# Will this change to a Trainium2 kernel pass its check?

The kernel runs 3 model parts in a row (ditxl, bertb, codegen350) on the 8 cores of one Trainium2 chip. It is written with Tile and Bass and kept as a source tree under src/, which a build step joins into one file. The check builds it, runs it in the instruction-level simulator with the race detector on, and compares the outputs with a reference. The source before the change passes.

## The change

~~~diff
--- a/src/bertb/heads.py
+++ b/src/bertb/heads.py
@@ -4,7 +4,7 @@
 from src.ditxl.config import NT as N
 BASE = dict(pe=4 * N + 4, max=2 * N, row=4, exp=2 * N, pv=2, mix=4)
 O_BANKS = (6, 7)
-def run(k):
+def run(k, between):
     t, s, pe = k.t, k.s, k.pe
     a = attn.Heads(c.NT, c.E, c.AUG, c.SCALE, qkv.BANKS, O_BANKS, (t.b_qT0, t.b_qT1), (t.b_kT0, t.b_kT1), t.b_vA, t.b_pT, t.b_nmax, t.b_rec, t.b_mix, BASE)
     pe.wait_ge(s.bq_act, 2)
@@ -14,6 +14,7 @@
             qkv.turn_v(k)
             pe.wait_ge(s.bq_act, 4)
         attn.s_tile(k, a, 0, i), attn.maximum(k, a, 0, i)
+    between()
     attn.row(k, a, 0, 0)
     attn.second_half(k, a)
 
--- a/src/bertb/qkv.py
+++ b/src/bertb/qkv.py
@@ -33,7 +33,7 @@
     for i in range(3):
         w = c.WQKV + i
         pe.wait_ge(k.ring[w % RING], 16 * (w // RING + 1))
-    pe.wait_ge(s.rd_dve, 10)
+    pe.wait_ge(s.dn_dve, 9)
     for p in range(2):
         pe.wait_ge((s.x_hand0, s.x_hand1)[p], exchange.RECV)
         for i in range(3):
--- a/src/ditxl/config.py
+++ b/src/ditxl/config.py
@@ -11,5 +11,5 @@
 AUG = 96
 M1, M2 = 18, 36
 B_MOD, B_O, B_DOWN, B_V, B_UP, B_Q, B_K, ROWS = 0, 36, 45, 54, 63, 68, 70, 72
-WM1, X, WK, WO, WM2, XO, WUP, WDN, LOADS = 0, 2, 8, 9, 11, 13, 15, 16, 18
+X, WM1, WK, WO, WM2, XO, WUP, WDN = (0, 1, 4, 5, 6, 7), 2, 8, 9, 11, 13, 15, 16
 
--- a/src/ditxl/ln1.py
+++ b/src/ditxl/ln1.py
@@ -24,11 +24,11 @@
     act.wait_ge(s.ln_tp, j + 1)
     act.copy(out, slot).then_inc(s.ln_ev, 1)
 def ln1(k, first, total):
-    for j in range(4):
-        moments(k, j)
-        if j == 0:
-            first()
-    rstd(k, 0), rstd(k, 1)
+    moments(k, 0), moments(k, 1)
+    rstd(k, 0)
+    first()
+    moments(k, 2), moments(k, 3)
+    rstd(k, 1)
     scale(k, 0), scale(k, 1)
     moments(k, 4), moments(k, 5)
     for j in range(c.NT):
@@ -39,6 +39,5 @@
         empty(k, j)
         if j == 1:
             rstd(k, 2)
-        if j == 3:
-            total()
+    total()
 
--- a/src/ditxl/load.py
+++ b/src/ditxl/load.py
@@ -8,8 +8,8 @@
     act.dma_start(t.d_rows1[:], g("b_mod")[0 : 2 * c.D].rearrange("(n p) -> n p", p=128)).then_inc(k.s.rows_1, 16)
 def short_rows(k):
     t, g = k.t, lambda n: k.ins["ditxl_" + n].rearrange("(k p) n -> p k n", p=128)
-    for engine, x, i, n, sem in ((k.act, 2, 0, "q", k.s.w_q), (k.pool, 3, 2, "v", k.s.w_v)):
-        load = c.X + x
+    for engine, x, i, n, sem in ((k.act, 3, 0, "q", k.s.w_q), (k.pool, 5, 2, "v", k.s.w_v)):
+        load = c.X[x]
         engine.wait_ge(k.ring[load % RING], 16 * (load // RING + 1))
         engine.dma_start(t.d_wqkv[:, i], g("w_" + n)).then_inc(sem, 16)
 def rows(k):
@@ -29,8 +29,8 @@
 def first(k):
     t, g = k.t, lambda n: k.ins["ditxl_" + n]
     x, wm, one = g("x").rearrange("(p j) d -> p j d", j=c.NT), g("w_mod"), 128 * c.M1
-    issue(k, c.WM1, [(t.d_wm1[:], wm[0:128, :one]), (t.d_wm1b[:], wm[128:144, :one])])
-    issue(k, c.X, [(t.d_x[:, j, :], x[:, j, :]) for j in range(c.NT)])
+    tile = lambda j: (t.d_x[:, j, :], x[:, j, :])
+    issue(k, c.X[0], [tile(0), tile(1), (t.d_wm1[:], wm[0:128, :one]), (t.d_wm1b[:], wm[128:144, :one]), tile(2), tile(3), tile(4), tile(5)])
     issue(k, c.WK, [(t.d_wqkv[:, 1], g("w_k").rearrange("(k p) n -> p k n", p=128))])
 def second(k):
     t, g = k.t, lambda n: k.ins["ditxl_" + n]
--- a/src/ditxl/mod.py
+++ b/src/ditxl/mod.py
@@ -3,7 +3,7 @@
 from src.common.setup import IDENT
 from src.common.stream import RING
 from src.ditxl import config as c
-def silu(k, bank):
+def cond(k, bank):
     t, s = k.t, k.s
     k.pe.wait_ge(s.su_pool, IDENT)
     k.pe.wait_ge(s.rows_m, 32)
@@ -15,6 +15,8 @@
     k.act.activation(t.d_th[:], t.d_cc[:], ACT.Tanh, scale=0.5).then_inc(s.md_act, 1)
     k.dve.wait_ge(s.md_dve, 1)
     k.dve.tensor_scalar(t.d_half[:], t.d_cc[:], 0.5, None, ALU.mult).then_inc(s.md_dve, 1)
+def silu(k):
+    t, s = k.t, k.s
     k.dve.wait_ge(s.md_dve, 2)
     k.dve.wait_ge(s.md_act, 1)
     k.dve.scalar_tensor_tensor(t.d_silu[:], t.d_th[:], 1.0, t.d_half[:], ALU.add, ALU.mult).then_inc(s.md_dve, 1)
--- a/src/ditxl/oproj.py
+++ b/src/ditxl/oproj.py
@@ -54,8 +54,8 @@
     t, s = k.t, k.s
     for p in range(c.PIECES):
         k.pool.wait_ge(s.op_dve, DVE * u + 6 + 3 * p + 3)
-        if u or p:
-            k.pool.wait_ge(s.sent_h2, exchange.SENT * (3 * u + p))
+        if p and u == 0:
+            k.pool.wait_ge(s.sent_h2, exchange.SENT * p)
         f = slice(3 * p, 3 * p + 3)
         exchange.gather(k, (t.d_h2a0, t.d_h2a1)[u][:, :, f, :], t.d_h2[:, u, f, :], getattr(s, f"x_h2_{u}{p}"), "R p k l -> S p R k l", sent=s.sent_h2)
 
--- a/src/ditxl/stats.py
+++ b/src/ditxl/stats.py
@@ -4,7 +4,7 @@
 from src.ditxl import config as c
 def moments(k, j):
     t, s, dve = k.t, k.s, k.dve
-    i = c.X + j
+    i = c.X[j]
     dve.wait_ge(k.ring[i % RING], 16 * (i // RING + 1))
     for b in range(3):
         dve.bn_stats(t.d_st[:, j, b, :], t.d_x[:, j, 384 * b : 384 * b + 384]).then_inc(s.sd_st, 1)
--- a/src/schedule.py
+++ b/src/schedule.py
@@ -13,16 +13,19 @@
 from src.common.warm import warm
 from src.ditxl import columns, down, heads, ln1, load, mod, oproj, out, own, qkv, up
 BF, ACT = mybir.dt.bfloat16, mybir.ActivationFunctionType
+def first_vectors(k):
+    mod.silu(k)
+    load.short_rows(k)
+    columns.first_biases(k, 6)
+    mod.first(k, 7)
 def start(k):
     k.act.preload_act_table_set("exp_and_others")
     setup.constants(k)
     load.early(k)
     qkv.fixed(k)
-    mod.silu(k, 7)
+    mod.cond(k, 7)
     k.act.preload_act_table_set("natural_log_exp_and_others")
-    load.short_rows(k)
-    columns.first_biases(k, 6)
-    ln1.ln1(k, lambda: mod.first(k, 7), lambda: mod.first_total(k, 7))
+    ln1.ln1(k, lambda: first_vectors(k), lambda: mod.first_total(k, 7))
     mod.apply_first(k)
 def ditxl(k):
     heads.run(k, {1: lambda: mod.second_total(k, 4), 2: lambda: own.own_rows(k, 4), 3: lambda: bqkv.columns(k, 4)})
@@ -40,23 +43,19 @@
     oproj.ln2_end(k, 1)
     k.act.preload_act_table(ACT.Gelu_apprx_tanh)
     up.up(k, 2)
-    oproj.send_h2(k, 1)
+    bqkv.fixed(k)
     down.residual(k, 0)
     down.down(k, 0, 0, 6)
-    k.pe.wait_ge(k.s.up_act, 5)
-    up.late(k, 0, 1), up.gelu(k, 1, 0, 1)
+    oproj.send_h2(k, 1)
+    down.down(k, 0, 6, 9)
     down.total(k, 0, 0), bqkv.hand_over(k, 0)
-    down.down(k, 0, 6, 9)
     down.total(k, 0, 1), bqkv.hand_over(k, 1)
-    up.late(k, 1, 2), up.gelu(k, 1, 1, 2)
-    down.total(k, 0, 2)
-    up.late(k, 2, 3), up.gelu(k, 1, 2, 3)
+    for m in range(3):
+        up.late(k, m, m + 1), up.gelu(k, 1, m, m + 1)
     k.act.preload_act_table_set("natural_log_exp_and_others")
 def bertb(k):
-    bqkv.fixed(k)
-    boproj.residual(k)
     bqkv.products(k), bqkv.empty(k)
-    bheads.run(k)
+    bheads.run(k, lambda: (down.total(k, 0, 2), boproj.residual(k)))
     boproj.send_mix(k, 8)
     up.late(k, 3, 1)
     boproj.project(k)
--- a/src/stream_order.py
+++ b/src/stream_order.py
@@ -10,15 +10,15 @@
     b.rows(k)
     b.first(k)
     g.rows(k)
-    g.keys(k, 2), g.keys(k, 3), b.up(k, 0)
+    g.keys(k, 2), g.keys(k, 3)
     wait(s.x_mix0, RECV)
-    b.up(k, 1)
+    b.up(k, 0)
     wait(s.at_pv, 2)
     wait(s.x_h2_02, RECV)
-    b.up(k, 2), b.up(k, 3)
+    b.up(k, 1), b.up(k, 2)
     wait(s.x_hand1, RECV)
     wait(s.op_pe, 10)
-    b.down(k, 0), g.keys(k, 0), b.down(k, 1)
+    b.up(k, 3), b.down(k, 0), g.keys(k, 0), b.down(k, 1)
     wait(s.x_bmix, RECV)
     b.down(k, 2)
     wait(s.rd_pe, 3)
~~~

## Review

The diff moves residual and total calls in src/schedule.py and reorders loads. This first look reads src/schedule.py as it stands before the change. In what order do the phases issue instructions around start, ditxl and bertb?

~~~text
$ cat -n src/schedule.py | sed -n '1,80p'
1	from concourse import mybir
2	from src.bertb import ff, qkv as bqkv
3	from src.bertb import heads as bheads
4	from src.bertb import oproj as boproj
5	from src.bertb import out as bout
6	from src.codegen350 import ff as cff
7	from src.codegen350 import keys, rot, scores
8	from src.codegen350 import qkv as cqkv
9	from src import stream_order as stream
10	from src.codegen350.load import COUNTS
11	from src.plan import FIRST, LOADED, SECOND, SUM
12	from src.common import exchange, setup
13	from src.common.warm import warm
14	from src.ditxl import columns, down, heads, ln1, load, mod, oproj, out, own, qkv, up
15	BF, ACT = mybir.dt.bfloat16, mybir.ActivationFunctionType
16	def start(k):
17	    k.act.preload_act_table_set("exp_and_others")
18	    setup.constants(k)
19	    load.early(k)
20	    qkv.fixed(k)
21	    mod.silu(k, 7)
22	    k.act.preload_act_table_set("natural_log_exp_and_others")
23	    load.short_rows(k)
24	    columns.first_biases(k, 6)
25	    ln1.ln1(k, lambda: mod.first(k, 7), lambda: mod.first_total(k, 7))
26	    mod.apply_first(k)
27	def ditxl(k):
28	    heads.run(k, {1: lambda: mod.second_total(k, 4), 2: lambda: own.own_rows(k, 4), 3: lambda: bqkv.columns(k, 4)})
29	    oproj.send_mix(k)
30	    k.pe.wait_ge(k.s.bc_dve, 1)
31	    keys.turns(k, 0, (1, 2, 3))
32	    keys.turned(k, k.pe, 3)
33	    oproj.project(k, 0), oproj.ln2_start(k, 0), oproj.ln2_end(k, 0), oproj.send_h2(k, 0)
34	    oproj.project(k, 1)
35	    keys.turns(k, 3, (1, 2, 3))
36	    keys.turned(k, k.pe, 6)
37	    up.up(k, 0)
38	    oproj.ln2_start(k, 1)
39	    up.up(k, 1)
40	    oproj.ln2_end(k, 1)
41	    k.act.preload_act_table(ACT.Gelu_apprx_tanh)
42	    up.up(k, 2)
43	    oproj.send_h2(k, 1)
44	    down.residual(k, 0)
45	    down.down(k, 0, 0, 6)
46	    k.pe.wait_ge(k.s.up_act, 5)
47	    up.late(k, 0, 1), up.gelu(k, 1, 0, 1)
48	    down.total(k, 0, 0), bqkv.hand_over(k, 0)
49	    down.down(k, 0, 6, 9)
50	    down.total(k, 0, 1), bqkv.hand_over(k, 1)
51	    up.late(k, 1, 2), up.gelu(k, 1, 1, 2)
52	    down.total(k, 0, 2)
53	    up.late(k, 2, 3), up.gelu(k, 1, 2, 3)
54	    k.act.preload_act_table_set("natural_log_exp_and_others")
55	def bertb(k):
56	    bqkv.fixed(k)
57	    boproj.residual(k)
58	    bqkv.products(k), bqkv.empty(k)
59	    bheads.run(k)
60	    boproj.send_mix(k, 8)
61	    up.late(k, 3, 1)
62	    boproj.project(k)
63	    up.late(k, 4, 2)
64	    boproj.ln_start(k)
65	    k.pe.wait_ge(k.s.up_act, 8)
66	    keys.turns(k, 6, (3,))
67	    boproj.ln_end(k)
68	    k.act.preload_act_table(ACT.Gelu_apprx_tanh)
69	    up.gelu(k, 1, 3, 1), up.gelu(k, 1, 4, 2)
70	    keys.turned(k, k.pe, 7)
71	    ff.up(k), ff.residual(k)
72	    k.act.preload_act_table_set("natural_log_exp_and_others")
73	    keys.turns(k, 7, (6,))
74	    ff.down(k)
75	    rot.ranks(k), rot.masks(k)
76	    keys.turned(k, k.pe, 8)
77	    ff.ln_start(k)
78	    down.down(k, 1, 0, 2)
79	    ff.ln_end(k)
80	    down.down(k, 1, 2, 3)
~~~

In src/schedule.py, down.total(k, 0, 2) at line 52 comes before bqkv.products at 58 and bheads.run at 59; the diff moves it inside bheads.run and drops the wait on up_act at line 46. This look follows the down calls. Which banks, counts and engines do down.down, residual and total use?

~~~text
$ cat -n src/ditxl/down.py | sed -n '1,60p'
1	from src.common import exchange
2	from src.common.kernel import ALU
3	from src.common.stream import RING
4	from src.ditxl import config as c
5	BANKS = ((0, 4, 5), (1, 2, 3))
6	SUM_BANKS = ((6, 7, 6), (1, 2, 3))
7	def down(k, u, first, last_chunk):
8	    t, s, pe, dve = k.t, k.s, k.pe, k.dve
9	    if first == 0:
10	        if u == 0:
11	            for i in (c.WDN, c.WDN + 1):
12	                pe.wait_ge(k.ring[i % RING], 16 * (i // RING + 1))
13	            pe.wait_ge(s.op_act, 12)
14	        else:
15	            dve.wait_ge(s.sent_ff, 3 * exchange.SENT)
16	    for m in range(first, last_chunk):
17	        if m >= 3:
18	            pe.wait_ge(s.dn_dve, 9 * u + m - 2)
19	        ps = k.bank(BANKS[u][m % 3])[:, :384]
20	        for j, n in enumerate(c.CHUNKS):
21	            if m == 0:
22	                pe.wait_ge(s.up_act, 5 * u + j + 1)
23	            mm = pe.matmul(ps, t.d_wdn[:n, j, 128 * m : 128 * m + 128], t.d_hid[:n, j, :], start=j == 0, stop=j == 4)
24	        mm.then_inc(s.dn_pe, 1)
25	        dve.wait_ge(s.dn_pe, 9 * u + m + 1)
26	        dve.tensor_copy(t.d_part[:, :, m, :], ps.rearrange("p (s l) -> p s l", s=8)).then_inc(s.dn_dve, 1)
27	        if m % 3 == 2:
28	            p = m // 3
29	            k.pool.wait_ge(s.dn_dve, 9 * u + m + 1)
30	            f = slice(m - 2, m + 1)
31	            exchange.scatter(k, (t.d_pr0, t.d_pr1)[u][:, :, f, :], t.d_part[:, :, f, :], getattr(s, f"x_ff_{u}{p}"), "R p S m l -> S p R m l", s.sent_ff)
32	def residual(k, u):
33	    t, dve = k.t, k.dve
34	    dve.tensor_tensor(t.d_r[:, u], t.d_r[:, u], t.d_mbd[:].unsqueeze(2).to_broadcast([128, c.KC, c.L]), ALU.add).then_inc(k.s.rd_dve, 1)
35	def total(k, u, p):
36	    t, s, pe, dve = k.t, k.s, k.pe, k.dve
37	    ps = k.bank(SUM_BANKS[u][p])[:, : 3 * c.L]
38	    f = slice(3 * p, 3 * p + 3)
39	    pe.wait_ge(getattr(s, f"x_ff_{u}{p}"), exchange.RECV)
40	    if u == 0:
41	        pe.wait_ge(s.up_act, 5)
42	        if p == 2:
43	            pe.wait_ge(s.rd_dve, 4)
44	    else:
45	        pe.wait_ge(s.dn_dve, 18)
46	    for r in range(8):
47	        mm = pe.matmul(ps, t.ident[:], (t.d_pr0, t.d_pr1)[u][:, r, f, :], start=r == 0, stop=r == 7)
48	    mm.then_inc(s.rd_pe, 1)
49	    dve.wait_ge(s.rd_pe, 3 * u + p + 1)
50	    if p == 0:
51	        dve.wait_ge(s.rd_dve, 10 * u + 1)
52	    for m in range(3):
53	        j = 3 * p + m
54	        dve.scalar_tensor_tensor(t.d_y[:, u, j, :], ps[:, c.L * m : c.L * m + c.L], t.d_mod[:, 3, j : j + 1], t.d_r[:, u, j, :], ALU.mult, ALU.add).then_inc(s.rd_dve, 1)
~~~

The diff also moves late chunk 0 in src/schedule.py behind totals 0 and 1, and late chunk 2 ahead of total 2, which that file does not explain. This look follows the up calls of lines 47 to 53. Which banks do up.late and up.gelu use, and what do they wait for?

~~~text
$ cat -n src/ditxl/up.py | sed -n '1,60p'
1	from src.common import exchange
2	from src.common.kernel import ACT
3	from src.common.stream import RING
4	from src.ditxl import config as c
5	BANKS = (1, 2, 3, 6, 7)
6	def up(k, p):
7	    t, s, pe = k.t, k.s, k.pe
8	    if p == 0:
9	        pe.wait_ge(k.ring[c.WUP % RING], 16 * (c.WUP // RING + 1))
10	    pe.wait_ge(getattr(s, f"x_h2_0{p}"), exchange.RECV)
11	    for m, n in enumerate(c.CHUNKS):
12	        for j in range(3 * p, 3 * p + 3):
13	            last = pe.matmul(k.bank(BANKS[m])[:n, :384], t.d_wup[:, j, 128 * m : 128 * m + n], t.d_h2a0[:, :, j, :], start=j == 0, stop=j == c.KC - 1)
14	        if p == c.PIECES - 1:
15	            last.then_inc(s.up_pe, 1)
16	    if p == c.PIECES - 1:
17	        for m in range(5):
18	            gelu(k, 0, m, BANKS[m])
19	def gelu(k, u, m, bank):
20	    t, s, act, n = k.t, k.s, k.act, c.CHUNKS[m]
21	    act.wait_ge(s.up_pe, 5 * u + m + 1)
22	    act.activation(t.d_hid[:n, m, :], k.bank(bank)[:n, :384], ACT.Gelu_apprx_tanh, bias=t.d_cols[:n, c.B_UP + m : c.B_UP + m + 1]).then_inc(s.up_act, 1)
23	def late(k, m, bank):
24	    t, s, pe, n = k.t, k.s, k.pe, c.CHUNKS[m]
25	    if m == 0:
26	        for p in range(c.PIECES):
27	            pe.wait_ge(getattr(s, f"x_h2_1{p}"), exchange.RECV)
28	        k.act.wait_ge(s.dn_pe, 9)
29	    for j in range(c.KC):
30	        last = pe.matmul(k.bank(bank)[:n, :384], t.d_wup[:, j, 128 * m : 128 * m + n], t.d_h2a1[:, :, j, :], start=j == 0, stop=j == c.KC - 1)
31	    last.then_inc(s.up_pe, 1)
~~~

For unit 0, down.total uses bank 6 for pieces 0 and 2 and bank 7 for piece 1, and late chunk 0 waits on ACT for dn_pe 9; gelu writes d_hid. The diff replaces rd_dve 10 by dn_dve 9 in src/bertb/qkv.py. Which banks and tiles do products and hand_over use there, and what guards them?

~~~text
$ cat -n src/bertb/qkv.py | sed -n '1,80p'
1	from src.common import exchange
2	from src.common.kernel import ACT, ALU, BF
3	from src.common.stream import RING
4	from src.bertb import config as c
5	from src.bertb.load import ROW_DMAS
6	BANKS = (0, 4, 5)
7	def columns(k, bank):
8	    t, s, pe = k.t, k.s, k.pe
9	    pe.wait_ge(s.own_dve, 2)
10	    pe.wait_ge(s.rows_b, 16 * ROW_DMAS)
11	    for i in (c.BROWS, c.BROWS + 1):
12	        pe.wait_ge(k.ring[i % RING], 16 * (i // RING + 1))
13	    ps = k.bank(bank, dt=BF)[:, : c.ROWS]
14	    pe.transpose(ps, t.b_rows[:], t.ident[: c.ROWS, : c.ROWS]).then_inc(s.bc_pe, 1)
15	    k.dve.wait_ge(s.bc_pe, 1)
16	    k.dve.tensor_copy(t.b_cols[:], ps).then_inc(s.bc_dve, 1)
17	def fixed(k):
18	    t, s, dve = k.t, k.s, k.dve
19	    dve.wait_ge(s.op_act, 12)
20	    for v in (t.b_qT0, t.b_qT1, t.b_kT0, t.b_kT1):
21	        dve.memset(v[64:128, :], 0.0).then_inc(s.bf_dve, 1)
22	    dve.memset(t.b_vA[:, :, :, c.E : c.E + 1], 1.0).then_inc(s.bf_dve, 1)
23	    dve.wait_ge(s.bf_dve, 4)
24	    for v in (t.b_kT0, t.b_kT1):
25	        dve.memset(v[c.AUG : c.AUG + 1, :], 1.0).then_inc(s.bf_dve, 1)
26	def hand_over(k, p):
27	    t, s = k.t, k.s
28	    f = slice(3 * p, 3 * p + 3)
29	    k.pool.wait_ge(s.rd_dve, 1 + 3 * p + 3)
30	    exchange.gather(k, t.b_xa[:, :, f, :], t.d_y[:, 0, f, :], (s.x_hand0, s.x_hand1)[p], "R p k l -> S p R k l")
31	def products(k):
32	    t, s, pe = k.t, k.s, k.pe
33	    for i in range(3):
34	        w = c.WQKV + i
35	        pe.wait_ge(k.ring[w % RING], 16 * (w // RING + 1))
36	    pe.wait_ge(s.rd_dve, 10)
37	    for p in range(2):
38	        pe.wait_ge((s.x_hand0, s.x_hand1)[p], exchange.RECV)
39	        for i in range(3):
40	            ps = k.bank(BANKS[i])[:, : c.T]
41	            for j in range(3 * p, 3 * p + 3):
42	                last = pe.matmul(ps, t.b_wqkv[:, i, j, :], t.b_xa[:, :, j, :], start=j == 0, stop=j == c.KC - 1)
43	            if p == 1:
44	                last.then_inc(s.bq_pe, 1)
45	def empty(k):
46	    t, s, act, dve = k.t, k.s, k.act, k.dve
47	    order = lambda ps: ps.rearrange("p (s i b) -> p i s b", s=8, i=c.NT)
48	    into = lambda out: out.rearrange("p (i s b) -> p i s b", s=8, i=c.NT)
49	    ps = [k.bank(b)[:, : c.T] for b in BANKS]
50	    act.wait_ge(s.bc_dve, 1)
51	    act.wait_ge(s.bf_dve, 7)
52	    dve.wait_ge(s.bc_dve, 1)
53	    dve.wait_ge(s.bf_dve, 7)
54	    act.wait_ge(s.bq_pe, 1)
55	    dve.wait_ge(s.bq_pe, 2)
56	    for h in range(2):
57	        at = slice(64 * h, 64 * h + 64)
58	        act.activation(into((t.b_qT0, t.b_qT1)[h][:64, :]), order(ps[0][at]), ACT.Identity, bias=t.b_cols[:64, c.B_Q + h : c.B_Q + h + 1]).then_inc(s.bq_act, 1)
59	        dve.tensor_scalar(into((t.b_kT0, t.b_kT1)[h][:64, :]), order(ps[1][at]), t.b_cols[:64, c.B_K + h : c.B_K + h + 1], None, ALU.add).then_inc(s.bq_dve, 1)
60	    act.wait_ge(s.bq_pe, 3)
61	    act.copy(into(t.b_vT[:]), order(ps[2])).then_inc(s.bq_act, 1)
62	def turn_v(k):
63	    t, s, pe, act = k.t, k.s, k.pe, k.act
64	    pe.wait_ge(s.bq_act, 3)
65	    ps = k.bank(BANKS[2], dt=BF)[:, : c.T]
66	    for i in range(c.NT):
67	        last = pe.transpose(ps[:, 128 * i : 128 * i + 128], t.b_vT[:, 128 * i : 128 * i + 128], t.ident[:])
68	    last.then_inc(s.bq_pe, 1)
69	    act.wait_ge(s.bq_pe, 4)
70	    act.copy(t.b_vA[:, :, :, : c.E], ps.rearrange("p (i h e) -> p i h e", i=c.NT, h=2)).then_inc(s.bq_act, 1)
~~~

The diff also places down.total(k, 0, 2) between maximum and row in src/bertb/heads.py, whose O_BANKS are 6 and 7, the banks of SUM_BANKS[0] in src/ditxl/down.py. This look follows the attn calls of that hunk. What does the PE wait for before the first write of an output bank?

~~~text
$ cat -n src/common/attn.py | sed -n '20,99p'
20	        pe.wait_ge(s.at_exp, b["exp"] + i - 1)
21	    r = i if h == 0 else n + 1 + 2 * i
22	    ps = slot(k, a, r)
23	    for x, w in spans(a):
24	        last = pe.matmul(ps[:, x : x + w], a.qT[h][:, 128 * i : 128 * i + 128], a.kT[h][:, x : x + w], start=True, stop=True)
25	    last.then_inc(s.at_pe, 1)
26	def maximum(k, a, h, i):
27	    s, dve, n = k.s, k.dve, a.n
28	    r = i if h == 0 else n + 1 + 2 * i
29	    dve.wait_ge(s.at_pe, a.b["pe"] + seen(a, r))
30	    dve.reduce_max(a.nmax[:, h * n + i : h * n + i + 1], slot(k, a, r)[:, : 128 * n], axis=AX.X, negate=True).then_inc(s.at_max, 1)
31	def parts(a):
32	    return (0, 4, a.n) if a.n > 4 else (0, 0, a.n)
33	def row(k, a, h, p):
34	    s, pe, n, b = k.s, k.pe, a.n, a.b
35	    r = n if h == 0 else 3 * n + 1
36	    first, last = parts(a)[p : p + 2]
37	    if p == 0 and h == 0:
38	        pe.wait_ge(s.at_max, b["max"] + n - 2)
39	    elif p == 0:
40	        pe.wait_ge(s.at_exp, b["exp"] + n - 1)
41	    if first == last:
42	        return
43	    pe.wait_ge(s.at_max, b["max"] + n * h + last)
44	    ps = slot(k, a, r)
45	    for i in range(first, last):
46	        mm = pe.matmul(ps[a.aug : a.aug + 1, 128 * i : 128 * i + 128], a.nmax[:, h * n + i : h * n + i + 1], k.t.ident[:], start=True, stop=True)
47	    mm.then_inc(s.at_pe, 1)
48	def empty_row(k, a, h, p, engine):
49	    n = a.n
50	    r = n if h == 0 else 3 * n + 1
51	    first, last = (128 * x for x in parts(a)[p : p + 2])
52	    if first == last:
53	        return
54	    engine.wait_ge(k.s.at_pe, a.b["pe"] + seen(a, r) - 1 + (p == 1))
55	    out, ps = a.qT[h][a.aug : a.aug + 1, first:last], slot(k, a, r)[a.aug : a.aug + 1, first:last]
56	    done = engine.copy(out, ps) if engine is k.act else engine.tensor_copy(out, ps)
57	    done.then_inc(k.s.at_row, 1)
58	def seen(a, r):
59	    more = a.n > 4
60	    return r + 1 + more * ((r >= a.n) + (r >= 3 * a.n + 1))
61	def t_tile(k, a, h, i):
62	    s, pe, n, b = k.s, k.pe, a.n, a.b
63	    if i == 0:
64	        pe.wait_ge(s.at_row, b["row"] + (h + 1) * (1 + (n > 4)))
65	    if h == 0:
66	        pe.wait_ge(s.at_max, b["max"] + n + i)
67	    elif i == 1:
68	        pe.wait_ge(s.at_exp, b["exp"] + n)
69	    elif i >= 3:
70	        pe.wait_ge(s.at_exp, b["exp"] + n + i - 2)
71	    r = n + 2 + 2 * i if h == 0 else 3 * n + 2 + i
72	    ps = slot(k, a, r)
73	    for x, w in spans(a):
74	        last = pe.matmul(ps[:, x : x + w], a.kT[h][:, 128 * i : 128 * i + 128], a.qT[h][:, x : x + w], start=True, stop=True)
75	    last.then_inc(s.at_pe, 1)
76	def exp(k, a, h, i):
77	    s, act, n = k.s, k.act, a.n
78	    r = n + 2 + 2 * i if h == 0 else 3 * n + 2 + i
79	    act.wait_ge(s.at_pe, a.b["pe"] + seen(a, r))
80	    act.activation(a.pT[:, h, i, :], slot(k, a, r)[:, : 128 * n], ACT.Exp, scale=a.scale).then_inc(s.at_exp, 1)
81	def pv(k, a, h, i):
82	    s, pe, n = k.s, k.pe, a.n
83	    pe.wait_ge(s.at_exp, a.b["exp"] + h * n + i + 1)
84	    w = a.e + 1
85	    o = k.bank(a.o_banks[h])
86	    for j in range(n):
87	        last = pe.matmul(o[:, w * j : w * j + w], a.pT[:, h, i, 128 * j : 128 * j + 128], a.vA[:, i, h, :w], start=i == 0 and j == 0, stop=i == n - 1, skip_group_check=True)
88	    if i == n - 1:
89	        last.then_inc(s.at_pv, 1)
90	def finish(k, a, h):
91	    s, dve, n, w = k.s, k.dve, a.n, a.e + 1
92	    o = k.bank(a.o_banks[h])[:, : n * w].rearrange("p (j w) -> p j w", w=w)
93	    dve.wait_ge(s.at_pv, a.b["pv"] + h + 1)
94	    if h == 1:
95	        dve.wait_ge(s.at_mix, a.b["mix"] + 2)
96	    dve.reciprocal(a.rec[:], o[:, :, a.e : a.e + 1]).then_inc(s.at_mix, 1)
97	    dve.wait_ge(s.at_mix, a.b["mix"] + 2 * h + 1)
98	    dve.tensor_mul(a.mix[:, :, a.e * h : a.e * h + a.e], o[:, :, : a.e], a.rec[:].to_broadcast([128, n, a.e])).then_inc(s.at_mix, 1)
99	def second_half(k, a, late={}):
~~~

products and empty use BANKS 0, 4, 5, and pv writes o_banks after at_exp without a wait on rd_dve. The open point from attn.py is whether bank 6 is drained by down.total before pv. Where do slot and s_tile stand in lines 1 to 20?

~~~text
$ cat -n src/common/attn.py | sed -n '1,20p'
1	from src.common.kernel import ACT, ALU, AX
2	class Heads:
3	    def __init__(self, n, e, aug, scale, slots, o_banks, qT, kT, vA, pT, nmax, rec, mix, base):
4	        self.n, self.e, self.aug, self.scale, self.slots, self.o_banks = n, e, aug, scale, slots, o_banks
5	        self.qT, self.kT, self.vA, self.pT, self.nmax, self.rec, self.mix = qT, kT, vA, pT, nmax, rec, mix
6	        self.b = base
7	def slot(k, a, r):
8	    return k.bank(a.slots[r % 3], 2 if a.n > 4 else 1)
9	def spans(a):
10	    return [(x, min(512, 128 * a.n - x)) for x in range(0, 128 * a.n, 512)]
11	def s_tile(k, a, h, i):
12	    s, pe, n, b = k.s, k.pe, a.n, a.b
13	    if h == 0 and i >= 3:
14	        pe.wait_ge(s.at_max, b["max"] + i - 2)
15	    elif h == 1 and i == 0:
16	        pe.wait_ge(s.at_max, b["max"] + n - 1)
17	    elif h == 1 and i == 1:
18	        pe.wait_ge(s.at_row, b["row"] + 1 + (n > 4))
19	    elif h == 1:
20	        pe.wait_ge(s.at_exp, b["exp"] + i - 1)
~~~

The first look at src/common/attn.py stopped at line 99, the head of second_half. This one searches for its calls, and for the placement of tiles that down.total, down.residual and the early fixed touch, among them d_pr0, d_r, d_mbd, b_qT, b_kT and b_vA. Which spans do these tiles have, and which engine runs empty_row?

~~~text
$ grep -rnE 'empty_row\(|^        (s_tile|t_tile|pv|maximum|exp|row|finish)\(|^ +(for|if|else).*second|\bd_pr0\b|\bd_mbd\b|\bb_[qk]T[01]\b|\bb_vA\b|\bb_pT\b|\bd_r\b|\bd_part\b|\bd_th\b|\bd_half\b' src
src/ditxl/down.py:26:        dve.tensor_copy(t.d_part[:, :, m, :], ps.rearrange("p (s l) -> p s l", s=8)).then_inc(s.dn_dve, 1)
src/ditxl/down.py:31:            exchange.scatter(k, (t.d_pr0, t.d_pr1)[u][:, :, f, :], t.d_part[:, :, f, :], getattr(s, f"x_ff_{u}{p}"), "R p S m l -> S p R m l", s.sent_ff)
src/ditxl/down.py:34:    dve.tensor_tensor(t.d_r[:, u], t.d_r[:, u], t.d_mbd[:].unsqueeze(2).to_broadcast([128, c.KC, c.L]), ALU.add).then_inc(k.s.rd_dve, 1)
src/ditxl/down.py:47:        mm = pe.matmul(ps, t.ident[:], (t.d_pr0, t.d_pr1)[u][:, r, f, :], start=r == 0, stop=r == 7)
src/ditxl/down.py:54:        dve.scalar_tensor_tensor(t.d_y[:, u, j, :], ps[:, c.L * m : c.L * m + c.L], t.d_mod[:, 3, j : j + 1], t.d_r[:, u, j, :], ALU.mult, ALU.add).then_inc(s.rd_dve, 1)
src/ditxl/plan.py:11:        ("d_th", [128, 2], F32, "ln1", "ln1"), ("d_half", [128, 2], F32, "ln1", "ln1"), ("d_silu", [128, 2], BF, "ln1", "attn"),
src/ditxl/plan.py:15:        ("d_mod", [128, 4, KC], F32, "attn", "cattn"), ("d_mbo", col, F32, "attn", "oproj"), ("d_mbd", col, F32, "attn", "cattn"),
src/ditxl/plan.py:44:        ("d_h2", ch, BF, f, "upn"), ("d_out", [L, 2, D], BF, "upn", "cattn"), ("d_r", ch, F32, f, "cattn"), ("d_y", ch, BF, "dnc", "cattn"),
src/ditxl/plan.py:51:        ("d_h2a0", every, BF, "oproj", "upn"), ("d_pr0", every, BF, "oproj", "upn"), ("d_h2a1", every, BF, "oproj", "boproj"),
src/ditxl/plan.py:52:        ("d_hid", [128, 5, 384], BF, "upc", "cqkv"), ("d_part", every, BF, "dnc", "cattn"), ("d_pr1", every, BF, "oproj", "cattn"),
src/ditxl/mod.py:15:    k.act.activation(t.d_th[:], t.d_cc[:], ACT.Tanh, scale=0.5).then_inc(s.md_act, 1)
src/ditxl/mod.py:17:    k.dve.tensor_scalar(t.d_half[:], t.d_cc[:], 0.5, None, ALU.mult).then_inc(s.md_dve, 1)
src/ditxl/mod.py:20:    k.dve.scalar_tensor_tensor(t.d_silu[:], t.d_th[:], 1.0, t.d_half[:], ALU.add, ALU.mult).then_inc(s.md_dve, 1)
src/ditxl/mod.py:94:    dve.tensor_mul(t.d_mbd[:], t.d_mod[:, 3, :], b[:, c.B_DOWN : c.B_DOWN + 9]).then_inc(s.md_dve, 1)
src/ditxl/heads.py:39:    attn.empty_row(k, a, 0, 0, k.act)
src/ditxl/oproj.py:41:            last = dve.scalar_tensor_tensor(t.d_r[:, u, f, :], out[:, c.L * m : c.L * m + c.L], t.d_mod[:, 0, f : f + 1], t.d_xb[:, u, f, :], ALU.mult, ALU.add)
src/ditxl/oproj.py:46:    return Norm(t.d_r[:, u], t.d_rb[:, u], t.d_c[:, u], t.d_sq[:, u], t.d_rstd[:, u], t.d_t[:, u], t.eps6[:], c.D, STATS[u], (s.op_pe, s.op_dve, s.op_act), base)
src/common/attn.py:48:def empty_row(k, a, h, p, engine):
src/common/attn.py:102:    empty_row(k, a, 0, 1, k.act)
src/common/attn.py:104:        s_tile(k, a, 1, i)
src/common/attn.py:105:        maximum(k, a, 1, i)
src/common/attn.py:106:        t_tile(k, a, 0, i)
src/common/attn.py:107:        exp(k, a, 0, i)
src/common/attn.py:111:    empty_row(k, a, 1, 0, k.dve)
src/common/attn.py:114:    empty_row(k, a, 1, 1, k.dve)
src/common/attn.py:116:        t_tile(k, a, 1, i)
src/common/attn.py:117:        exp(k, a, 1, i)
src/bertb/plan.py:11:        ("b_wqkv", [128, 3, KC, 128], BF, "load", "bqkv"), ("b_wo", [128, KC, D], BF, "load", "boproj"), ("b_pT", [128, 2, NT, T], BF, "battn", "battn"),
src/bertb/plan.py:28:        ("b_vT", [128, T], BF, "bqkv", "bqkv"), ("b_vA", [128, NT, 2, E + 1], BF, "upc", "battn"),
src/bertb/qkv.py:20:    for v in (t.b_qT0, t.b_qT1, t.b_kT0, t.b_kT1):
src/bertb/qkv.py:22:    dve.memset(t.b_vA[:, :, :, c.E : c.E + 1], 1.0).then_inc(s.bf_dve, 1)
src/bertb/qkv.py:24:    for v in (t.b_kT0, t.b_kT1):
src/bertb/qkv.py:58:        act.activation(into((t.b_qT0, t.b_qT1)[h][:64, :]), order(ps[0][at]), ACT.Identity, bias=t.b_cols[:64, c.B_Q + h : c.B_Q + h + 1]).then_inc(s.bq_act, 1)
src/bertb/qkv.py:59:        dve.tensor_scalar(into((t.b_kT0, t.b_kT1)[h][:64, :]), order(ps[1][at]), t.b_cols[:64, c.B_K + h : c.B_K + h + 1], None, ALU.add).then_inc(s.bq_dve, 1)
src/bertb/qkv.py:70:    act.copy(t.b_vA[:, :, :, : c.E], ps.rearrange("p (i h e) -> p i h e", i=c.NT, h=2)).then_inc(s.bq_act, 1)
src/bertb/heads.py:9:    a = attn.Heads(c.NT, c.E, c.AUG, c.SCALE, qkv.BANKS, O_BANKS, (t.b_qT0, t.b_qT1), (t.b_kT0, t.b_kT1), t.b_vA, t.b_pT, t.b_nmax, t.b_rec, t.b_mix, BASE)
~~~

In attn.py exp(0, i) follows t_tile(0, i) at lines 106 to 107. src/ditxl/plan.py line 51 gives d_pr0 the span oproj to upn, while the late total now reads it after products. This look reads that plan. Where are d_pr0 and the tiles around it placed, and what follows them?

~~~text
$ cat -n src/ditxl/plan.py | sed -n '1,75p'
1	from concourse import mybir
2	from src.common.arena import run
3	from src.ditxl.config import D, E, KC, L, M1, M2, NT, ROWS, T
4	BF, F32 = mybir.dt.bfloat16, mybir.dt.float32
5	def columns(at):
6	    col = [128, KC]
7	    return run(
8	        at,
9	        ("d_rows", [ROWS, 128], BF, "load", "ln1"), ("d_cols", [128, ROWS], F32, "ln1", "cattn"), ("d_bm", [128, M2], F32, "ln1", "attn"),
10	        ("d_rows1", [M1, 128], BF, "load", "ln1"), ("d_b1", [128, M1], F32, "ln1", "ln1"), ("d_cond", [2, 128], BF, "load", "ln1"), ("d_cc", [128, 2], F32, "ln1", "ln1"),
11	        ("d_th", [128, 2], F32, "ln1", "ln1"), ("d_half", [128, 2], F32, "ln1", "ln1"), ("d_silu", [128, 2], BF, "ln1", "attn"),
12	        ("d_m1", [128, M1], F32, "ln1", "ln1"), ("d_m1r", [M1, 128], F32, "ln1", "ln1"),
13	        ("d_sh1", col, F32, "ln1", "qkv"), ("d_sc1", col, F32, "ln1", "qkv"),
14	        ("d_m2", [128, M2], F32, "qkv", "attn"), ("d_m2r", [M2, 128], F32, "qkv", "attn"),
15	        ("d_mod", [128, 4, KC], F32, "attn", "cattn"), ("d_mbo", col, F32, "attn", "oproj"), ("d_mbd", col, F32, "attn", "cattn"),
16	        ("d_st", [128, NT, 3, 6], F32, "ln1", "ln1"), ("d_mv", [128, NT, 2], F32, "ln1", "ln1"), ("d_rs", [128, NT], F32, "ln1", "ln1"),
17	        ("d_nmax", [128, 2 * NT], BF, "attn", "attn"), ("d_rec", [128, NT, 1], F32, "attn", "attn"),
18	    )
19	def early(at):
20	    x, at = run(at, ("d_x", [128, NT, D], BF, "load", "ln1"), ("d_xh", [128, 3, D], BF, "ln1", "ln1"))
21	    p, _ = run(x[0][3], ("d_pT", [128, 2, NT, T], BF, "attn", "attn"))
22	    qk, _ = run(x[0][3], ("d_qk", [128, NT, 288], BF, "qkv", "qkv"))
23	    xt, at = run(at, ("d_xT", [128, KC, T], BF, "ln1", "ln1"), ("d_wm1", [128, 128 * M1], BF, "load", "ln1"), ("d_wm1b", [16, 128 * M1], BF, "load", "ln1"))
24	    w, _ = run(xt[0][3], ("d_wm2", [128, 128 * M2], BF, "qkv", "attn"), ("d_wm2b", [16, 128 * M2], BF, "qkv", "attn"))
25	    rest, at = run(
26	        at,
27	        ("d_hT", [128, KC, T], BF, "ln1", "qkv"), ("d_wqkv", [128, 3, KC, 144], BF, "load", "qkv"),
28	        *((f"d_{n}T{h}", [128, T], BF, "load", "attn") for n in "qk" for h in range(2)), ("d_vA", [128, NT, 2, E + 1], BF, "load", "attn"),
29	    )
30	    return x + p + qk + xt + w + rest, at
31	def middle(at):
32	    return run(at, ("d_wo", [128, KC, D], BF, "load", "oproj"), ("d_wup", [128, KC, 576], BF, "load", "boproj"), ("d_wdn", [128, 5, D], BF, "load", "cqkv"))
33	def rows(at):
34	    ch, f = [128, 2, KC, L], "oproj"
35	    first, mid = run(
36	        at,
37	        ("d_mix", [128, NT, 144], BF, "attn", "attn"), ("d_mr", [L, 2, 8, 144], BF, "load", f), ("d_xo", [2 * L, D], BF, "load", f),
38	        ("d_xb", ch, F32, "attn", f), ("d_mT", ch, BF, f, f), ("d_rb", ch, BF, f, f), ("d_c", ch, BF, f, f),
39	        ("d_sq", ch, BF, f, f), ("d_rstd", [128, 2, L], F32, f, f), ("d_t", ch, BF, f, f),
40	    )
41	    blocks, _ = run(mid, ("d_m1a", [M1, 8, 128], F32, "load", "ln1"), ("d_m2a", [M2, 8, 128], F32, "load", "attn"))
42	    last, end = run(
43	        mid,
44	        ("d_h2", ch, BF, f, "upn"), ("d_out", [L, 2, D], BF, "upn", "cattn"), ("d_r", ch, F32, f, "cattn"), ("d_y", ch, BF, "dnc", "cattn"),
45	    )
46	    return first + blocks + last, end
47	def ff(at):
48	    every = [128, 8, KC, L]
49	    return run(
50	        at,
51	        ("d_h2a0", every, BF, "oproj", "upn"), ("d_pr0", every, BF, "oproj", "upn"), ("d_h2a1", every, BF, "oproj", "boproj"),
52	        ("d_hid", [128, 5, 384], BF, "upc", "cqkv"), ("d_part", every, BF, "dnc", "cattn"), ("d_pr1", every, BF, "oproj", "cattn"),
53	    )
~~~

The Ditxl plan lists spans by phase name, and the last grep shows b_vT, b_vA and b_pT in src/bertb/plan.py. This look reads that plan. Which tiles have a span that starts at bqkv or battn?

~~~text
$ cat -n src/bertb/plan.py | sed -n '1,60p'
1	from concourse import mybir
2	from src.common.arena import run
3	from src.bertb.config import D, E, FF, HC, KC, L, NT, ROWS, T
4	BF, F32 = mybir.dt.bfloat16, mybir.dt.float32
5	def columns(at):
6	    return run(at, ("b_rows", [ROWS, 128], BF, "load", "qkv"), ("b_cols", [128, ROWS], F32, "qkv", "cout"), ("b_up", [HC, 128], BF, "load", "bup"))
7	UP, DN = [128, KC, 768], [128, 6, D]
8	def first(at):
9	    return run(
10	        at,
11	        ("b_wqkv", [128, 3, KC, 128], BF, "load", "bqkv"), ("b_wo", [128, KC, D], BF, "load", "boproj"), ("b_pT", [128, 2, NT, T], BF, "battn", "battn"),
12	        ("b_wup0", UP, BF, "load", "bup"), ("b_wup1", UP, BF, "load", "bup"),
13	    )
14	def ff(at):
15	    return run(at, ("b_wup2", UP, BF, "oproj", "bup"), ("b_wup3", UP, BF, "oproj", "bup"), ("b_wdn0", DN, BF, "oproj", "bdn"))
16	def over_round0(at):
17	    return run(at, ("b_wdn3", DN, BF, "bqkv", "bdn"))
18	def over_wo(at):
19	    return run(at, ("b_wdn1", DN, BF, "upc", "bdn"), ("b_wdn2", DN, BF, "upc", "bdn"), ("b_out", [L, D], BF, "bout", "bout"))
20	def over_up(at):
21	    return run(at, ("b_hid", [128, HC, L], BF, "bup", "bdn"), ("b_x1b", [128, KC, L], F32, "bup", "bdn"))
22	def acts(at):
23	    ch = [128, KC, L]
24	    return run(
25	        at,
26	        ("b_xa", [128, 8, KC, L], BF, "upc", "bqkv"),
27	        *((f"b_{n}{h}", [128, T], BF, "upc", "battn") for n in ("qT", "kT") for h in range(2)),
28	        ("b_vT", [128, T], BF, "bqkv", "bqkv"), ("b_vA", [128, NT, 2, E + 1], BF, "upc", "battn"),
29	        ("b_nmax", [128, 2 * NT], BF, "battn", "battn"), ("b_rec", [128, NT, 1], F32, "battn", "battn"),
30	        ("b_mix", [128, NT, 128], BF, "battn", "battn"), ("b_mr", [L, 8, 128], BF, "upc", "boproj"), ("b_mT", ch, BF, "boproj", "boproj"),
31	        ("b_xb", ch, F32, "bqkv", "boproj"), ("b_r", ch, F32, "boproj", "bdn"), ("b_rb", ch, BF, "boproj", "bdn"), ("b_c", ch, BF, "boproj", "bdn"),
32	        ("b_sq", ch, BF, "boproj", "bdn"), ("b_rstd", [128, L], F32, "boproj", "bdn"), ("b_t", ch, BF, "boproj", "bdn"),
33	        ("b_x1", ch, BF, "boproj", "bdn"), ("b_y", ch, BF, "bdn", "bout"),
34	    )
~~~

The grep pointed at src/common/attn.py lines 102 to 117, which lie in second_half, whose body was not fully printed. This look reads it from line 99. Does pv(0, 0), which writes bank 6, stand behind a DVE result that comes after down.total(k, 0, 2)?

~~~text
$ cat -n src/common/attn.py | sed -n '99,130p'
99	def second_half(k, a, late={}):
100	    n = a.n
101	    row(k, a, 0, 1)
102	    empty_row(k, a, 0, 1, k.act)
103	    for i in range(n):
104	        s_tile(k, a, 1, i)
105	        maximum(k, a, 1, i)
106	        t_tile(k, a, 0, i)
107	        exp(k, a, 0, i)
108	        if i:
109	            pv(k, a, 0, i - 1)
110	    row(k, a, 1, 0)
111	    empty_row(k, a, 1, 0, k.dve)
112	    pv(k, a, 0, n - 1)
113	    row(k, a, 1, 1)
114	    empty_row(k, a, 1, 1, k.dve)
115	    for i in range(n):
116	        t_tile(k, a, 1, i)
117	        exp(k, a, 1, i)
118	        if i:
119	            pv(k, a, 1, i - 1)
120	        else:
121	            finish(k, a, 0)
122	        late.get(i, lambda: None)()
123	    pv(k, a, 1, n - 1)
124	    finish(k, a, 1)
~~~

Lines 103 to 109 of src/common/attn.py put pv(0, 0) behind t_tile(0, 1), which waits at line 66 for a maximum issued on DVE after the total. The plan of bertb places b_wdn3 in over_round0. Where are acts and over_round0 placed, who waits on rd_dve, rd_pe or sent_h2, who reads X or LOADS, and how is b_xb written?

~~~text
$ grep -rnE 's\.sent_h2|\bLOADS\b|\b[a-z]\.X\b|rd_dve, |rd_pe, |b_xb|\bacts\(|over_round0|over_wo|RING =|(d|ditxl)\.(rows|ff|early|middle|columns)\(' src
src/ditxl/down.py:34:    dve.tensor_tensor(t.d_r[:, u], t.d_r[:, u], t.d_mbd[:].unsqueeze(2).to_broadcast([128, c.KC, c.L]), ALU.add).then_inc(k.s.rd_dve, 1)
src/ditxl/down.py:43:            pe.wait_ge(s.rd_dve, 4)
src/ditxl/down.py:48:    mm.then_inc(s.rd_pe, 1)
src/ditxl/down.py:49:    dve.wait_ge(s.rd_pe, 3 * u + p + 1)
src/ditxl/down.py:51:        dve.wait_ge(s.rd_dve, 10 * u + 1)
src/ditxl/down.py:54:        dve.scalar_tensor_tensor(t.d_y[:, u, j, :], ps[:, c.L * m : c.L * m + c.L], t.d_mod[:, 3, j : j + 1], t.d_r[:, u, j, :], ALU.mult, ALU.add).then_inc(s.rd_dve, 1)
src/ditxl/stats.py:7:    i = c.X + j
src/ditxl/config.py:14:WM1, X, WK, WO, WM2, XO, WUP, WDN, LOADS = 0, 2, 8, 9, 11, 13, 15, 16, 18
src/ditxl/load.py:12:        load = c.X + x
src/ditxl/load.py:33:    issue(k, c.X, [(t.d_x[:, j, :], x[:, j, :]) for j in range(c.NT)])
src/ditxl/out.py:7:    pe.wait_ge(s.rd_dve, 10 * u + 10)
src/ditxl/oproj.py:58:            k.pool.wait_ge(s.sent_h2, exchange.SENT * (3 * u + p))
src/ditxl/oproj.py:60:        exchange.gather(k, (t.d_h2a0, t.d_h2a1)[u][:, :, f, :], t.d_h2[:, u, f, :], getattr(s, f"x_h2_{u}{p}"), "R p k l -> S p R k l", sent=s.sent_h2)
src/schedule.py:19:    load.early(k)
src/schedule.py:149:        k.pool.wait_ge(s.sent_h2, 6 * exchange.SENT)
src/common/stream.py:1:RING = 8
src/plan.py:12:D_COLS, at = d.columns(at)
src/plan.py:15:EARLY, MIDDLE_AT = d.early(EARLY_AT)
src/plan.py:16:D_FF, b_ff_at = d.ff(EARLY_AT)
src/plan.py:19:B_ROUND0, round0_end = b.over_round0(EARLY_AT)
src/plan.py:23:MIDDLE, ROWS_AT = d.middle(MIDDLE_AT)
src/plan.py:25:B_OVER_WO, over_wo_end = b.over_wo(MIDDLE_AT)
src/plan.py:31:ROWS, FIRST_AT = d.rows(ROWS_AT)
src/plan.py:32:B_ACTS, acts_end = b.acts(ROWS_AT)
src/plan.py:35:C_ACTS, c_acts_end = c.acts(FIRST_AT + 13824)
src/plan.py:41:assert received_end <= EARLY_AT + 2 * 6912 and k0_end <= MIDDLE_AT and weights_end <= k0_at and over_wo_end <= ff_at and k1_end <= ff_at + 10368
src/stream_order.py:8:    d.rows(k)
src/stream_order.py:24:    wait(s.rd_pe, 3)
src/bertb/plan.py:16:def over_round0(at):
src/bertb/plan.py:18:def over_wo(at):
src/bertb/plan.py:22:def acts(at):
src/bertb/plan.py:31:        ("b_xb", ch, F32, "bqkv", "boproj"), ("b_r", ch, F32, "boproj", "bdn"), ("b_rb", ch, BF, "boproj", "bdn"), ("b_c", ch, BF, "boproj", "bdn"),
src/bertb/qkv.py:29:    k.pool.wait_ge(s.rd_dve, 1 + 3 * p + 3)
src/bertb/qkv.py:36:    pe.wait_ge(s.rd_dve, 10)
src/bertb/oproj.py:9:    dve.wait_ge(s.rd_dve, 7)
src/bertb/oproj.py:11:    dve.tensor_tensor(t.b_xb[:], t.d_y[:, 0, : c.KC, :], t.b_cols[:, c.B_O : c.B_O + 6].unsqueeze(2).to_broadcast([128, c.KC, c.L]), ALU.add).then_inc(s.bo_dve, 1)
src/bertb/oproj.py:35:        dve.tensor_tensor(t.b_r[:, f, :], out.rearrange("p (f l) -> p f l", l=c.L), t.b_xb[:, f, :], ALU.add).then_inc(s.bo_dve, 1)
src/codegen350/plan.py:26:def acts(at):
~~~

The grep shows b_xb waits on rd_dve 7, stream_order.py line 24 waits on rd_pe 3 before a late load, acts lies over rows, and LOADS has no reader. Over_round0 lies at EARLY_AT over d_ff. For the start hunks: which statistics counts does rstd wait for, and which banks does mod use?

~~~text
$ grep -rnE 's\.(sd_|ln_)|d_xh|d_m1r|d_m1\[|BANKS =|slot|def (moments|rstd|scale|turn|first|first_total|total|first_biases)\(|bank\(bank|WM1' src/ditxl
src/ditxl/down.py:5:BANKS = ((0, 4, 5), (1, 2, 3))
src/ditxl/down.py:6:SUM_BANKS = ((6, 7, 6), (1, 2, 3))
src/ditxl/down.py:35:def total(k, u, p):
src/ditxl/stats.py:5:def moments(k, j):
src/ditxl/stats.py:10:        dve.bn_stats(t.d_st[:, j, b, :], t.d_x[:, j, 384 * b : 384 * b + 384]).then_inc(s.sd_st, 1)
src/ditxl/stats.py:11:    dve.wait_ge(s.sd_st, 3 * j + 3)
src/ditxl/stats.py:12:    dve.bn_aggr(t.d_mv[:, j, :], t.d_st[:, j, :, :]).then_inc(s.sd_ag, 1)
src/ditxl/stats.py:13:def rstd(k, p):
src/ditxl/stats.py:18:    act.wait_ge(s.sd_ag, 2 * p + 2)
src/ditxl/stats.py:19:    act.activation(out, t.d_mv[:, 2 * p : 2 * p + 2, 1], ACT.Ln, bias=t.eps6[:]).then_inc(s.sd_act, 1)
src/ditxl/stats.py:20:    act.wait_ge(s.sd_act, 2 * p + 1)
src/ditxl/stats.py:21:    act.activation(out, out, ACT.Exp, scale=-0.5).then_inc(s.sd_act, 1)
src/ditxl/config.py:14:WM1, X, WK, WO, WM2, XO, WUP, WDN, LOADS = 0, 2, 8, 9, 11, 13, 15, 16, 18
src/ditxl/plan.py:12:        ("d_m1", [128, M1], F32, "ln1", "ln1"), ("d_m1r", [M1, 128], F32, "ln1", "ln1"),
src/ditxl/plan.py:20:    x, at = run(at, ("d_x", [128, NT, D], BF, "load", "ln1"), ("d_xh", [128, 3, D], BF, "ln1", "ln1"))
src/ditxl/columns.py:4:def first_biases(k, bank):
src/ditxl/columns.py:7:    ps = k.bank(bank, dt=BF)[:, : c.M1]
src/ditxl/columns.py:15:    ps = k.bank(bank, dt=BF)[:, : c.ROWS]
src/ditxl/mod.py:10:    ps = k.bank(bank, dt=BF)[:, :2]
src/ditxl/mod.py:43:def total(k, bank, n, every, sem, dve_at):
src/ditxl/mod.py:48:        last = pe.matmul(k.bank(bank)[:, :n], every[:, r, :], t.ident_f[:n, :n], start=r == 0, stop=r == 7)
src/ditxl/mod.py:50:def first(k, bank):
src/ditxl/mod.py:51:    t, ps = k.t, k.bank(bank)
src/ditxl/mod.py:52:    sums(k, ps, t.d_wm1, range(c.M1), c.WM1)
src/ditxl/mod.py:53:    rest(k, ps, t.d_wm1b, c.M1, c.WM1 + 1, t.d_m1, 1)
src/ditxl/mod.py:54:    rows(k, ps, c.M1, t.d_m1, t.d_m1r, 1, 3)
src/ditxl/mod.py:55:    exchange.gather(k, t.d_m1a[:], t.d_m1r[:], k.s.x_m1, "R b f -> S b R f")
src/ditxl/mod.py:56:def first_total(k, bank):
src/ditxl/mod.py:59:    ps = k.bank(bank)
src/ditxl/mod.py:67:    dve.wait_ge(s.ln_ev, c.NT)
src/ditxl/mod.py:69:    act.wait_ge(s.ln_ev, c.NT)
src/ditxl/mod.py:77:    sums(k, k.bank(bank), k.t.d_wm2, range(c.M2), c.WM2)
src/ditxl/mod.py:79:    rest(k, k.bank(bank), k.t.d_wm2b, c.M2, c.WM2 + 1, k.t.d_m2, 4)
src/ditxl/mod.py:82:    rows(k, k.bank(bank), c.M2, t.d_m2, t.d_m2r, 4, 7)
src/ditxl/mod.py:91:    dve.tensor_add(t.d_mod[:].rearrange("p m f -> p (m f)"), k.bank(bank)[:, : c.M2], t.d_bm[:]).then_inc(s.md_dve, 1)
src/ditxl/own.py:9:    ps = k.bank(bank, dt=BF)[:, : c.KC * 2 * c.L].rearrange("p (f h l) -> p f h l", h=2, l=c.L)
src/ditxl/up.py:5:BANKS = (1, 2, 3, 6, 7)
src/ditxl/up.py:22:    act.activation(t.d_hid[:n, m, :], k.bank(bank)[:n, :384], ACT.Gelu_apprx_tanh, bias=t.d_cols[:n, c.B_UP + m : c.B_UP + m + 1]).then_inc(s.up_act, 1)
src/ditxl/up.py:30:        last = pe.matmul(k.bank(bank)[:n, :384], t.d_wup[:, j, 128 * m : 128 * m + n], t.d_h2a1[:, :, j, :], start=j == 0, stop=j == c.KC - 1)
src/ditxl/load.py:29:def first(k):
(56 lines in all)
~~~

The last result showed that rstd waits for two aggregates per pair at src/ditxl/stats.py line 18, and that first and its sums take their bank as an argument; it did not show the slots of ln1 or lines 56 to 70 of mod.py in full. Those stay open with low weight. Does the check of the changed kernel agree with a pass?

## Verdict

1. The diff delays down.total(k, 0, 2) into bertb heads, replaces rd_dve 10 by dn_dve 9 before products, moves bqkv.fixed earlier, and reorders loads and ln1.
2. Products write banks 0, 4, 5 (qkv.py 6); the unit 0 down chunks use those banks and their copies raise dn_dve (down.py 5, 26). Count 9 covers them.
3. Bank 6 weighs most. Formerly rd_dve 10 guarded it. Now pv(0, 0) follows t_tile(0, 1), which waits for the maximum(1, 0) count (attn.py 66, 103-109); that maximum stands on DVE behind the late total. Total 2 itself waits for rd_dve 4 (down.py 43).
4. d_pr0 is still read late. b_wdn3 overlies that region at EARLY_AT, but its stream wait is rd_pe 3, which the late total raises. Acts lie at ROWS_AT, apart from it.
5. boproj.residual waits for rd_dve 7 and stays behind the total on DVE, so d_y is ready.
6. Late up chunks: gelu overwrites d_hid only behind ACT's wait for dn_pe 9 (up.py 28). The total's up_act 5 wait precedes late on PE.
7. send_h2 waits count only earlier gathers; the schedule.py 149 wait for six remains.
8. Loads: X maps tiles to 0, 1, 4 to 7 and WM1 to 2, 3; rstd waits for its pair (stats.py 18). LOADS has no other reader.
9. Open: ln1 slots, stream issue, exchange queue limits and the DVE completion rule were not read. They likely hold.

Forecast: passes.

## The check

~~~text
tile_stack_ditxl_bertb_codegen350.py: 43 modules, 1815 lines
Relative error of output 0 in the simulator: 2.491e-03
Relative error of output 1 in the simulator: 5.698e-03
Relative error of output 2 in the simulator: 7.306e-03
1 passed
~~~

## What the pass rests on

The check passed with three relative errors below 1e-2, in agreement with the answer; it does not show why. In heads.py of bertb the late total stands before row and second_half, which together with the at_max wait of t_tile(0, 1) places its reads of bank 6 ahead of pv(0, 0). Does the check fail once the callback stands after second_half?

The order of between() before second_half guards bank 6. The total writes that bank on PE and DVE empties it before maximum(1, 0), for which t_tile(0, 1) and so pv(0, 0) wait. After second_half the total on PE would wait for up_act 5 and rd_dve 4, both long reached, and for x_ff_02. The DVE reads of bank 6 in finish(k, a, 0) are issued after the last DVE result that PE awaits in that half, empty_row(1, 1), so nothing orders them before the matmul of the total. A data race on bank 6 should be reported.

~~~diff
--- a/src/bertb/heads.py
+++ b/src/bertb/heads.py
@@ -14,7 +14,7 @@
             qkv.turn_v(k)
             pe.wait_ge(s.bq_act, 4)
         attn.s_tile(k, a, 0, i), attn.maximum(k, a, 0, i)
-    between()
     attn.row(k, a, 0, 0)
     attn.second_half(k, a)
+    between()
 
~~~

The run should fail with a RaceCondition on PSUM bank 6 between the PE matmul of down.total(k, 0, 2) and the DVE reads of finish for head 0.

~~~text
tile_stack_ditxl_bertb_codegen350.py: 43 modules, 1815 lines
E   concourse.bass_interp.WorkerRaceCondition: Worker process crashed during simulation: 1 (exit code 1), 2 (exit code 1), 3 (exit code 1), 4 (exit code 1), 5 (exit code 1), 6 (exit code 1), 7 (exit code 1), 8 (exit code 1)
E   Worker 1 raised bass_rust.PsumBankConflict: PSUM bank conflict (core 0): PE WRITE(banks) and the earlier DVE READ(banks) both use PSUM bank 6, partitions 0-31, and nothing orders them: the earlier instruction is DVE instruction #157 and engine PE is only synchronized with DVE instructions through #155. Two engines may not access one 2048-byte PSUM bank within the same 32-partition quadrant at the same time, reads included and whether or not their bytes overlap (here partitions 0-127 on DVE and 0-127 on PE): the bank is one single-ported RAM per partition and the hardware does not arbitrate. On trn2 the NEFF runs to completion and NRT reports TRAINIUM_NC_ERROR_TYPE_PSUM_COLLISION (NRT_EXEC_COMPLETED_WITH_ERR, code 1004), a colliding read can return corrupted data and a colliding Activation or DVE write is mostly dropped; measured for every pairing of a PE write, an Activation read or write and a DVE read or write in one block, clean across quadrants and across banks. Order the two with a semaphore wait, or put them on different banks. (neuron-cc's scheduler fences such pairs, in a
E   Prior Instruction I-3093 : DVE TensorTensor wait:S[at_mix]>=5 out=[dt.bfloat16@timed_kernel/b_mix_205_set:[[384, 128], [128, 3], [1, 64]]] in=[dt.float32@banks_set+3072:[[4096, 128], [65, 3], [1, 64]], dt.float32@timed_kernel/b_rec_204_set:[[3, 128], [1, 3], [0, 64]]] op=AluOpType.mult  update:S[at_mix]++1 layer=timed_kernel
E   Current Instruction I-3121 :  PE Matmult wait:S[rd_dve]>=4 out=[dt.float32@banks_set+3072:[[4096, 128], [1, 144]]] in=[dt.bfloat16@timed_kernel/d_pr0_154_set+288:[[3456, 128], [1, 144]], dt.bfloat16@timed_kernel/ident_94_set:[[128, 128], [1, 128]]] start_tensor_calc=True stop_tensor_calc=False tile_size=(128, 128) tile_position=(0, 0)  layer=timed_kernel
E   Prior READ AP: PhysicalAccessPattern(ap=[[4096, 128], [65, 3], [1, 64]], offset=3072, dtype=dt.float32, dynamic_ap_info=None, memref='banks', memsetref='banks_set', shape_register=None, bass_ap=None)
E   Current WRITE AP: PhysicalAccessPattern(ap=[[4096, 128], [1, 144]], offset=3072, dtype=dt.float32, dynamic_ap_info=None, memref='banks', memsetref='banks_set', shape_register=None, bass_ap=None)
E   Prior Instruction Traceback:
E     File "test_sim_stack_ditxl_bertb_codegen350.py", line 1161, in test_tile_stack_ditxl_bertb_codegen350
E       _rtest()
E     File "test_sim_stack_ditxl_bertb_codegen350.py", line 867, in test_tile_stack_ditxl_bertb_codegen350
E       _ret = tile_stack_ditxl_bertb_codegen350_kernel(tc, ins, outs)
E     File "src/main.py:27, in tile_stack_ditxl_bertb_codegen350_kernel
E       schedule__program(k)
E     File "src/schedule.py:130, in schedule__program
E       schedule__bertb(k)
E     File "src/schedule.py:58, in schedule__bertb
E       bertb_heads__run(k, lambda: (ditxl_down__total(k, 0, 2), bertb_oproj__residual(k)))
E     File "src/bertb/heads.py:18, in bertb_heads__run
E       common_attn__second_half(k, a)
E     File "src/common/attn.py:121, in common_attn__second_half
E       common_attn__finish(k, a, 0)
E     File "src/common/attn.py:98, in common_attn__finish
E       dve.tensor_mul(a.mix[:, :, a.e * h : a.e * h + a.e], o[:, :, : a.e], a.rec[:].to_broadcast([128, n, a.e])).then_inc(s.at_mix, 1)
E   Current Instruction Traceback:
E     File "test_sim_stack_ditxl_bertb_codegen350.py", line 1161, in test_tile_stack_ditxl_bertb_codegen350
E       _rtest()
E     File "test_sim_stack_ditxl_bertb_codegen350.py", line 867, in test_tile_stack_ditxl_bertb_codegen350
E       _ret = tile_stack_ditxl_bertb_codegen350_kernel(tc, ins, outs)
E     File "src/main.py:27, in tile_stack_ditxl_bertb_codegen350_kernel
E       schedule__program(k)
E     File "src/schedule.py:130, in schedule__program
E       schedule__bertb(k)
E     File "src/schedule.py:58, in schedule__bertb
E       bertb_heads__run(k, lambda: (ditxl_down__total(k, 0, 2), bertb_oproj__residual(k)))
E     File "src/bertb/heads.py:19, in bertb_heads__run
E       between()
E     File "src/schedule.py:58, in <lambda>
E       bertb_heads__run(k, lambda: (ditxl_down__total(k, 0, 2), bertb_oproj__residual(k)))
E     File "src/ditxl/down.py:47, in ditxl_down__total
E       mm = pe.matmul(ps, t.ident[:], (t.d_pr0, t.d_pr1)[u][:, r, f, :], start=r == 0, stop=r == 7)
E   (The other workers' errors are in this exception's `raised`, and on stderr.)
1 failed
~~~

## Why

In the changed kernel, down.total(k, 0, 2) uses PSUM bank 6, which pv for head 0 writes later. In src/common/attn.py, pv(0, 0) follows t_tile(0, 1) on PE, whose at_max wait needs maximum(1, 0), issued on DVE behind the total's reads. With between() after second_half, worker 1 reported the total's matmul against the tensor_mul of finish(k, a, 0) in bank 6: DVE instruction #157, with PE synchronized through #155. That run bears out the placement of the total before second_half; it does not isolate the at_max wait, dn_dve 9 or the load changes.

In both passing versions the total's use of bank 6 was ordered before head 0's pv, while the failing one put its matmul after finish's bank reads with no wait covering them.

Read before the verdict: src/schedule.py:1-80, src/ditxl/down.py:1-60, src/ditxl/up.py:1-60, src/bertb/qkv.py:1-80, src/common/attn.py:20-99, src/common/attn.py:1-20, src/ditxl/plan.py:1-75, src/bertb/plan.py:1-60, src/common/attn.py:99-130.
